# Will this change to a Trainium2 kernel pass its check?

The kernel runs 3 model parts in a row (bertb, ebf, cerebras) on the 8 cores of one Trainium2 chip. It is written with Tile and Bass and kept as a source tree under src/, which a build step joins into one file. The check builds it, runs it in the instruction-level simulator with the race detector on, and compares the outputs with a reference. The source before the change passes.

## The change

~~~diff
--- a/src/common/sems.py
+++ b/src/common/sems.py
@@ -14,7 +14,7 @@
     granted: object
     done: tuple
 ATT = ("sc", "mx", "nm", "rw", "rc", "st", "ex", "av", "mv")
-RX = ("mix0a", "mix0b", "mix0c", "key0", "key1", "val0", "val1", "hand", "seg2", "mix2a", "mix2b", "row2a", "row2b", "sum2a", "sum2b", "out0", "out1", "out2a", "out2b", "kv_free", "hand_free", "cer_free")
+RX = ("mix0a", "mix0b", "mix0c", "key", "val", "hand", "seg2", "mix2a", "mix2b", "row2a", "row2b", "sum2a", "sum2b", "out0", "out1", "out2a", "out2b", "kv_free", "hand_free", "cer_free")
 FIRST = ("pid", "wk", "wq", "wv", "x0", "x1", "x2", "x3", "x4", "vec", "row", "rows0", "xpad", "own", "bcast", "bcast0", "pbpad", "row1", "row2", "vec2", "xs2", "ebf_bias0", "ebf_bias1")
 def alloc(tc):
     new = tc.alloc_semaphore
--- a/src/ebf/attend.py
+++ b/src/ebf/attend.py
@@ -14,8 +14,8 @@
         k, y, t = self.k, self.y, self.k.t
         if pair:
             y.wait(k.nc.tensor, self.done["biased", 2 * pair - 1])
-        if pair in (0, 3):
-            k.nc.tensor.wait_ge(k.s.rx[f"key{pair // 3}"], 16)
+        if pair == 0:
+            k.nc.tensor.wait_ge(k.s.rx["key"], 16)
         for g in range(3):
             for h in (2 * pair, 2 * pair + 1):
                 rows = slice(64 * (h % 2), 64 * (h % 2) + 64)
@@ -58,8 +58,8 @@
         self.done["copy", h] = y.up("act", engine.copy(dst, self.turned(h))) if h % 2 else y.up("dve", engine.tensor_copy(dst, self.turned(h)))
     def product(self, h):
         k, y, t = self.k, self.y, self.k.t
-        if h in (0, 6):
-            k.nc.tensor.wait_ge(k.s.rx[f"val{h // 6}"], 16)
+        if h == 0:
+            k.nc.tensor.wait_ge(k.s.rx["val"], 16)
         y.wait(k.nc.tensor, self.done["copy", h], *([self.done["bank7"]] if h == 8 else []))
         pairs = [(t["probT"][:, h % 2, g, :], t["value_all"][:, 2 * (g % 3) + g // 3, HEAD * h : HEAD * h + HEAD]) for g in range(6)]
         self.done["product", h] = y.up("pe", accumulate(k.nc, k.arena.bank(6, 128, HEAD, HEAD * h), pairs))
--- a/src/ebf/gate.py
+++ b/src/ebf/gate.py
@@ -61,13 +61,17 @@
 def gains(k, y, scaled):
     nc, t = k.nc, k.t
     gain, bias = cols(t["vec"], column("ebf_g_s"), 12), cols(t["vec"], column("ebf_b_s"), 12)
-    y.wait(nc.vector, scaled)
-    y.wait(nc.scalar, scaled)
-    for c in range(7):
-        y.up("dve", nc.vector.tensor_scalar(t["uT"][:, c, :], t["cT"][:, c, :], gain[c], bias[c], ALU.mult, ALU.add))
-    for c in range(7, 12):
-        y.up("act", nc.scalar.activation(out=t["uT"][:, c, :], in_=t["cT"][:, c, :], func=ACT.Identity, bias=bias[c], scale=gain[c]))
-    return y.at("dve"), y.at("act")
+    for engine in (nc.vector, nc.gpsimd, nc.scalar):
+        y.wait(engine, scaled)
+    for c in range(12):
+        out, src = t["uT"][:, c, :], t["cT"][:, c, :]
+        if c < 7:
+            y.up("dve", nc.vector.tensor_scalar(out, src, gain[c], bias[c], ALU.mult, ALU.add))
+        elif c < 10:
+            y.up("pool", nc.gpsimd.tensor_scalar(out, src, gain[c], bias[c], ALU.mult, ALU.add))
+        else:
+            y.up("act", nc.scalar.activation(out=out, in_=src, func=ACT.Identity, bias=bias[c], scale=gain[c]))
+    return y.at("dve"), y.at("pool"), y.at("act")
 def edges(k, y, gained):
     t = k.t
     y.wait(k.nc.vector, *gained)
--- a/src/ebf/hand.py
+++ b/src/ebf/hand.py
@@ -4,7 +4,7 @@
 def norm_rows(k, n):
     nc, s, t = k.nc, k.s, k.t
     m, x = 32, t["y1"][0:32, :]
-    nc.gpsimd.wait_ge(s.tx, 112)
+    nc.gpsimd.wait_ge(s.tx, 80)
     nc.gpsimd.wait_ge(s.dve, n.dve)
     nc.gpsimd.wait_ge(s.act, n.act)
     exchange.gather(k, k.dram["y1_all"][:, :], x, "seg2", "R p f -> S (R p) f")
--- a/src/ebf/norm_in.py
+++ b/src/ebf/norm_in.py
@@ -2,20 +2,25 @@
 from src.common.mm import cols, halves
 from src.common.vec import column
 from src.ebf.config import EPS, LOC
-def emit(k, n):
+def emit(k, y):
     nc, s, t = k.nc, k.s, k.t
     x = t["y0b"][:]
-    nc.vector.wait_ge(s.dve, n.dve)
-    norm.stats(nc, s, n.dve, halves(x), t["stat"], LOC, 16, EPS, t["par"])
-    norm.apply(nc, s, n.dve + 4, n.pool + 1, t["xhat"][:], x, t["stat"], LOC, 16)
-    nc.tensor.wait_ge(s.dve, n.dve + 5)
+    y.wait(nc.vector, y.at("dve"))
+    norm.stats(nc, s, y.n.dve, halves(x), t["stat"], LOC, 16, EPS, t["par"])
+    norm.apply(nc, s, y.n.dve + 4, y.n.pool + 1, t["xhat"][:], x, t["stat"], LOC, 16)
+    y.add(dve=5, pool=1)
+    y.wait(nc.tensor, y.at("dve"))
     transpose.to_psum(nc, s, k.arena, t["xhat"], t["ident"], LOC, (0, 1))
-    nc.vector.wait_ge(s.pe, n.pe + 1)
-    nc.scalar.wait_ge(s.pe, n.pe + 2)
+    y.add(pe=2)
+    nc.vector.wait_ge(s.pe, y.n.pe - 1)
+    nc.scalar.wait_ge(s.pe, y.n.pe)
+    marks = []
     for out, g, b in (("haT", "ebf_g_a", "ebf_b_a"), ("hgT", "ebf_g_g", "ebf_b_g")):
         outs = [t[out][:, c, :] for c in range(6)]
         gain, bias = cols(t["vec"], column(g), 6), cols(t["vec"], column(b), 6)
         transpose.out_dve(nc, s, k.arena, outs, gain, bias, LOC, 0)
         transpose.out_act(nc, s, k.arena, outs, gain, bias, LOC, 1)
-    return n._replace(dve=n.dve + 11, pool=n.pool + 1, act=n.act + 6, pe=n.pe + 2)
+        y.add(dve=3, act=3)
+        marks.append((y.at("dve"), y.at("act")))
+    return marks
 
--- a/src/ebf/project.py
+++ b/src/ebf/project.py
@@ -2,70 +2,49 @@
 from src.common.mm import accumulate, cols, pair
 from src.common.types import ACT, ALU
 from src.common.vec import column
-from src.ebf.config import D, LOC, OWN, own
+from src.ebf.config import LOC, OWN, own
 from src.ebf.plan import B_V
-KEY_DONE = (2, 1, 3, 2, 5, 3)
-KEY_PE = (1, 2, 3, 5, 6, 7)
-VALUE_PE = (4, 8)
-def keys_values(k, n):
+def keys_values(k, y, turned):
     nc, s, t = k.nc, k.s, k.t
-    out, src = t["ha_own"][:, :, 0:OWN].rearrange("p c (g q) -> p c g q", g=3), t["haT"][:].rearrange("p c (g q) -> p c g q", g=3)
-    nc.vector.wait_ge(s.dve, n.dve - 3)
-    nc.vector.wait_ge(s.act, n.act - 3)
-    nc.vector.tensor_copy(out, src[:, :, :, 4:36]).then_inc(s.dve, 1)
     stream.arrived(nc.tensor, s, k.u["ebf_k"])
-    nc.tensor.wait_ge(s.dve, n.dve - 3)
-    nc.tensor.wait_ge(s.act, n.act - 3)
-    for half in range(2):
-        for m in range(3 * half, 3 * half + 3):
-            key(k, n, m)
-        value(k, n, half)
-    return n._replace(pe=n.pe + 8, dve=n.dve + 5, act=n.act + 4)
-def key(k, n, m):
-    nc, s, t = k.nc, k.s, k.t
+    y.wait(nc.tensor, *turned)
+    keys = []
+    for m in range(6):
+        keys.append(key(k, y, m, keys[m - 2] if m >= 2 else None))
+        if m == 0:
+            out, src = t["ha_own"][:, :, 0:OWN].rearrange("p c (g q) -> p c g q", g=3), t["haT"][:].rearrange("p c (g q) -> p c g q", g=3)
+            y.wait(nc.vector, *turned)
+            y.wait(nc.tensor, y.up("dve", nc.vector.tensor_copy(out, src[:, :, :, 4:36])))
+    stream.arrived(nc.tensor, s, k.u["ebf_v"])
+    nc.tensor.wait_ge(s.first["row1"], 48)
+    y.wait(nc.tensor, y.at("pool"))
+    return keys[4:], [value(k, y, b) for b in range(2)]
+def key(k, y, m, free):
+    nc, t = k.nc, k.t
     bias = cols(t["vec"], column("ebf_b_k"), 6)[m]
-    engine, count = (s.act, n.act) if m % 2 else (s.dve, n.dve)
-    ps, w = k.arena.bank(2 + m % 2, 128, OWN), k.u["ebf_k"].tensor
-    free = (engine, count + KEY_DONE[m - 2]) if m >= 2 else None
-    accumulate(nc, ps, [(w[:, c, 128 * m : 128 * m + 128], own(t["haT"][:, c, :])) for c in range(6)], after=free).then_inc(s.pe, 1)
-    dst = t["key_own"][:, m, :]
+    ps, w, dst = k.arena.bank(2 + m % 2, 128, OWN), k.u["ebf_k"].tensor, t["key_own"][:, m, :]
+    there = y.up("pe", accumulate(nc, ps, [(w[:, c, 128 * m : 128 * m + 128], own(t["haT"][:, c, :])) for c in range(6)], after=free))
+    y.wait(nc.scalar if m % 2 else nc.vector, there)
     if m % 2:
-        nc.scalar.wait_ge(s.pe, n.pe + KEY_PE[m])
-        nc.scalar.activation(out=dst, in_=ps, func=ACT.Identity, bias=bias).then_inc(s.act, 1)
-    else:
-        nc.vector.wait_ge(s.pe, n.pe + KEY_PE[m])
-        nc.vector.tensor_scalar(dst, ps, bias, None, ALU.add).then_inc(s.dve, 1)
-def value(k, n, b):
-    nc, s, t = k.nc, k.s, k.t
-    w = k.u["ebf_v"]
-    if b == 0:
-        stream.arrived(nc.tensor, s, w)
-        nc.tensor.wait_ge(s.first["row1"], 48)
-        nc.tensor.wait_ge(s.dve, n.dve + 1)
-        nc.tensor.wait_ge(s.pool, n.pool)
+        return y.up("act", nc.scalar.activation(out=dst, in_=ps, func=ACT.Identity, bias=bias))
+    return y.up("dve", nc.vector.tensor_scalar(dst, ps, bias, None, ALU.add))
+def value(k, y, b):
+    nc, t = k.nc, k.t
     ps, part = pair(k.arena, 6, 128)[:, b], slice(384 * b, 384 * b + 384)
     accumulate(nc, ps, [(t["ones"][:, 0:128], t["rows1"][:, B_V + 384 * b : B_V + 384 * b + 384])], stop=False)
-    accumulate(nc, ps, [(t["ha_own"][:, c, :], w.tensor[:, c, part]) for c in range(6)], start=False).then_inc(s.pe, 1)
+    there = y.up("pe", accumulate(nc, ps, [(t["ha_own"][:, c, :], k.u["ebf_v"].tensor[:, c, part]) for c in range(6)], start=False))
     dst, src = t["value_own"][:, part], pair(k.arena, 6, OWN)[:, b]
-    if b:
-        nc.scalar.wait_ge(s.pe, n.pe + VALUE_PE[b])
-        nc.scalar.copy(dst, src).then_inc(s.act, 1)
-    else:
-        nc.vector.wait_ge(s.pe, n.pe + VALUE_PE[b])
-        nc.vector.tensor_copy(dst, src).then_inc(s.dve, 1)
-def send(k, n):
-    nc, s, t = k.nc, k.s, k.t
-    nc.gpsimd.wait_ge(s.tx, 48)
+    y.wait(nc.scalar if b else nc.vector, there)
+    return y.up("act", nc.scalar.copy(dst, src)) if b else y.up("dve", nc.vector.tensor_copy(dst, src))
+def send(k, y, keys, values):
+    nc, t = k.nc, k.t
+    nc.gpsimd.wait_ge(k.s.tx, 48)
     exchange.granted(k, "kv_free")
-    for i in range(2):
-        nc.gpsimd.wait_ge(s.dve, n.dve - 2 + 2 * i)
-        nc.gpsimd.wait_ge(s.act, n.act - 3 + 2 * i)
-        part = slice(3 * i, 3 * i + 3)
-        to, mine = t["key_all"][:, :, part].rearrange("p r m q -> p r (m q)"), t["key_own"][:, part].rearrange("p m q -> p (m q)")
-        exchange.gather(k, to, mine, f"key{i}", "R p f -> S p R f")
-        nc.gpsimd.wait_ge(s.act if i else s.dve, n.act if i else n.dve - 1)
-        part = slice(384 * i, 384 * i + 384)
-        exchange.gather(k, t["value_all"][:, :, part], t["value_own"][:, part], f"val{i}", "R (g i) f -> S (R i) g f", g=6)
+    y.wait(nc.gpsimd, *keys)
+    to, mine = t["key_all"][:].rearrange("p r m q -> p r (m q)"), t["key_own"][:].rearrange("p m q -> p (m q)")
+    exchange.gather(k, to, mine, "key", "R p f -> S p R f")
+    y.wait(nc.gpsimd, *values)
+    exchange.gather(k, t["value_all"][:], t["value_own"][:], "val", "R (g i) f -> S (R i) g f", g=6)
 def queries(k, n):
     nc, s, t = k.nc, k.s, k.t
     w = k.u["ebf_q"]
--- a/src/schedule.py
+++ b/src/schedule.py
@@ -77,7 +77,7 @@
     nc.sync.wait_ge(s.tx, 48)
     upto = [u.name for u in units].index("ebf_out0") + 1
     stream.load(nc, s, units[2:upto])
-    nc.sync.wait_ge(s.rx["val1"], 16)
+    nc.sync.wait_ge(s.tx, 80)
     stream.load(nc, s, units[upto:])
     flow.run(x1_pads)
     n = norms.norm_m1(k, y.n, bertb_plan.AFTER["down", 1, 23])
@@ -99,17 +99,19 @@
     k.nc.sync.wait_ge(k.s.rx["mix0a"], 16)
     step(10, 11)
 def ebf(k, n, pid):
-    n = norm_in.emit(k, n)
-    n = ebf_project.keys_values(k, n)
-    keys = n.dve
-    ebf_project.send(k, n)
+    y = Tally(k, n)
+    h_a, h_g = norm_in.emit(k, y)
+    keys, values = ebf_project.keys_values(k, y, h_a)
+    ready = y.n.dve
+    ebf_project.send(k, y, keys, values)
+    n = y.n
     n = norms.norm_m0(k, n, bertb_plan.PE_END)
     normed = n.dve
     y = Tally(k, n)
     taps.merge(k, y, 0, 4)
     n = taps.prob_rows(k, y.n)
     rows = k.s.pool, n.pool
-    y = Tally(k, gate.up(k, n, keys, normed))
+    y = Tally(k, gate.up(k, n, ready, normed))
     scaled = gate.scale(k, y)
     y.n = ebf_project.queries(k, y.n)
     queries = y.at("act")
~~~

## Review

The change merges the key and value gathers, moves tx counts and re-orders PE waits. To start: which lines of src/ name tx, key0, val0, key1, val1, key_done or the gathers?

~~~text
$ grep -rnE 's\.tx|key[01]"|val[01]"|\.gather\(|"tx"|norm_in|ebf_project|KEY_DONE|keys_values|gate\.(up|scale|gains)|gains\(|rx\[' src
src/ebf/hand.py:7:    nc.gpsimd.wait_ge(s.tx, 112)
src/ebf/hand.py:10:    exchange.gather(k, k.dram["y1_all"][:, :], x, "seg2", "R p f -> S (R p) f")
src/ebf/hand.py:29:    exchange.gather(k, to, mine, "hand", "R p f -> S p R f")
src/ebf/project.py:7:KEY_DONE = (2, 1, 3, 2, 5, 3)
src/ebf/project.py:10:def keys_values(k, n):
src/ebf/project.py:29:    free = (engine, count + KEY_DONE[m - 2]) if m >= 2 else None
src/ebf/project.py:58:    nc.gpsimd.wait_ge(s.tx, 48)
src/ebf/project.py:65:        exchange.gather(k, to, mine, f"key{i}", "R p f -> S p R f")
src/ebf/project.py:68:        exchange.gather(k, t["value_all"][:, :, part], t["value_own"][:, part], f"val{i}", "R (g i) f -> S (R i) g f", g=6)
src/ebf/gate.py:61:def gains(k, y, scaled):
src/ebf/attend.py:18:            k.nc.tensor.wait_ge(k.s.rx[f"key{pair // 3}"], 16)
src/ebf/attend.py:62:            k.nc.tensor.wait_ge(k.s.rx[f"val{h // 6}"], 16)
src/schedule.py:18:from src.ebf import gate, hand, merge, mlp, norm_in, taps
src/schedule.py:22:from src.ebf import project as ebf_project
src/schedule.py:77:    nc.sync.wait_ge(s.tx, 48)
src/schedule.py:80:    nc.sync.wait_ge(s.rx["val1"], 16)
src/schedule.py:99:    k.nc.sync.wait_ge(k.s.rx["mix0a"], 16)
src/schedule.py:102:    n = norm_in.emit(k, n)
src/schedule.py:103:    n = ebf_project.keys_values(k, n)
src/schedule.py:105:    ebf_project.send(k, n)
src/schedule.py:112:    y = Tally(k, gate.up(k, n, keys, normed))
src/schedule.py:113:    scaled = gate.scale(k, y)
src/schedule.py:114:    y.n = ebf_project.queries(k, y.n)
src/schedule.py:116:    gained = gate.gains(k, y, scaled)
src/common/exchange.py:5:    k.nc.gpsimd.remote_dma_broadcast_einops(out, in_, remote_sem=k.s.rx[sem], local_sem=k.s.tx, rearrange=pattern)
src/common/exchange.py:7:    k.nc.gpsimd.remote_dma_broadcast_einops(out, in_, remote_sem=k.s.rx[sem], local_sem=k.s.tx, repeat=pattern, sizes=sizes or None)
src/common/exchange.py:13:    k.nc.gpsimd.remote_sem_update_broadcast(remote_sem=k.s.rx[sem], local_sem=k.s.granted)
src/common/exchange.py:15:    k.nc.gpsimd.wait_ge(k.s.rx[sem], ARRIVED)
src/common/exchange.py:24:                out_ap=out, in_ap=in_, remote_sem=k.s.rx[sem], local_sem=k.s.sent, pid=to.pnc, routing_id=to.rid, dma_engine_mask=mask
src/common/exchange.py:31:            k.nc.gpsimd.wait_ge(k.s.rx[sem], count * sum(engines(r) for r in range(N_CORE)))
src/common/exchange.py:40:    k.nc.gpsimd.wait_ge(k.s.tx, ARRIVED * broadcasts)
src/common/sems.py:17:RX = ("mix0a", "mix0b", "mix0c", "key0", "key1", "val0", "val1", "hand", "seg2", "mix2a", "mix2b", "row2a", "row2b", "sum2a", "sum2b", "out0", "out1", "out2a", "out2b", "kv_free", "hand_free", "cer_free")
src/common/sems.py:30:        tx=new("tx"),
src/cerebras/mlp.py:19:    nc.vector.wait_ge(s.rx["row2" + "ab"[i]], 16)
src/cerebras/mlp.py:99:    nc.tensor.wait_ge(s.rx["sum2" + "ab"[i]], 16)
src/cerebras/project.py:18:    nc.tensor.wait_ge(s.rx["hand"], 16)
src/cerebras/project.py:20:    nc.vector.wait_ge(s.rx["hand"], 16)
src/cerebras/attend.py:39:        exchange.gather(k, t["mix_all"][:, :, part], t["mix_own"][:, part], sem, "R p f -> S p R f")
src/cerebras/load.py:37:    k.nc.sync.wait_ge(k.s.rx["seg2"], 16)
src/cerebras/out.py:16:        nc.tensor.wait_ge(s.rx["mix2a" if i == 0 else "mix2b"], 16)
(42 lines in all)
~~~

The list shows tx waits at project.py 58, schedule.py 77, hand.py 7 and an absolute count helper at exchange.py 40. What do exchange.py lines 1 to 60 wait on and with which counts?

~~~text
$ cat -n src/common/exchange.py | sed -n '1,60p'
1	from concourse import replica_groups as groups
2	N_CORE = 8
3	ARRIVED = 16
4	def scatter(k, out, in_, sem, pattern):
5	    k.nc.gpsimd.remote_dma_broadcast_einops(out, in_, remote_sem=k.s.rx[sem], local_sem=k.s.tx, rearrange=pattern)
6	def gather(k, out, in_, sem, pattern, **sizes):
7	    k.nc.gpsimd.remote_dma_broadcast_einops(out, in_, remote_sem=k.s.rx[sem], local_sem=k.s.tx, repeat=pattern, sizes=sizes or None)
8	def grant(k, sem, pe=0, dve=0):
9	    if pe:
10	        k.nc.gpsimd.wait_ge(k.s.pe, pe)
11	    if dve:
12	        k.nc.gpsimd.wait_ge(k.s.dve, dve)
13	    k.nc.gpsimd.remote_sem_update_broadcast(remote_sem=k.s.rx[sem], local_sem=k.s.granted)
14	def granted(k, sem):
15	    k.nc.gpsimd.wait_ge(k.s.rx[sem], ARRIVED)
16	def arms(k):
17	    for arm in k.nc.gpsimd.switch_core_id(n=128):
18	        rank = arm.logical % N_CORE
19	        phys = groups.logical_to_physical_core_id(arm.logical - rank)
20	        to = type(arm.pa).from_phys(phys)
21	        mask = groups.get_dma_mask_from_physical(arm.pa.phys, phys)
22	        def send(out, in_, sem):
23	            k.nc.gpsimd.remote_dma(
24	                out_ap=out, in_ap=in_, remote_sem=k.s.rx[sem], local_sem=k.s.sent, pid=to.pnc, routing_id=to.rid, dma_engine_mask=mask
25	            )
26	        yield rank, send
27	def collect(k, sem, count, done, buffer):
28	    k.nc.gpsimd.clobber_nop([k.nc.gpsimd.lower_ap(buffer[:])])
29	    for arm in k.nc.gpsimd.switch_core_id(n=128):
30	        if arm.logical % N_CORE == 0:
31	            k.nc.gpsimd.wait_ge(k.s.rx[sem], count * sum(engines(r) for r in range(N_CORE)))
32	    k.nc.gpsimd.nop().then_inc(done, 1)
33	def close(k, n, done):
34	    for sem, count in ((k.s.pe, n.pe), (k.s.act, n.act), (k.s.dve, n.dve)):
35	        k.nc.gpsimd.wait_ge(sem, count)
36	    k.nc.gpsimd.nop().then_inc(done, 1)
37	def leave(k, broadcasts, sends):
38	    for arm in k.nc.gpsimd.switch_core_id(n=128):
39	        k.nc.gpsimd.wait_ge(k.s.sent, engines(arm.logical % N_CORE) * sends)
40	    k.nc.gpsimd.wait_ge(k.s.tx, ARRIVED * broadcasts)
41	    k.nc.gpsimd.wait_ge(k.s.granted, ARRIVED * 3)
42	def engines(rank):
43	    return 16 if rank < 4 else 8
~~~

The list places the schedule callers in schedule.py. In what order do the stages and sync loads stand?

~~~text
$ cat -n src/schedule.py | sed -n '24,103p'
24	    nc = tc.nc
25	    with ExitStack() as stack:
26	        arena = A.Arena(nc, stack)
27	        t = consts.tensors(arena) | bertb_plan.tensors(arena) | ebf_plan.tensors(arena)
28	        early, late = t | cer_plan.early(arena), cer_plan.tensors(arena)
29	        t = early | late
30	        shapes = {"y0": [1280, 768], "y1": [768, 768], "y1_all": [256, 768], "xpad": [264, 768], "pbpad": [12, ebf_plan.PB]}
31	        dram = {name: nc.dram_tensor(f"{name}_rows", shape, BF16) for name, shape in shapes.items()}
32	        k = Kernel(nc, sems.alloc(tc), t, {}, arena, ins, dram, {})
33	        d0, d1 = k.s.done
34	        first = [x[:] for x in early.values()] + [arena.psum[:]] + [dram[x][:] for x in ("y1", "y1_all", "xpad", "pbpad")]
35	        with tc.tile_critical(name="bertb_ebf", done={(d0, 1): [dram["y0"][:]], (d0, 2): first}):
36	            first_loads(k)
37	            pid = consts.index(k)
38	            k.u.update(stream.place(arena, bertb_plan.units(ins) + ebf_plan.units(ins, dram["pbpad"], pid) + cer_plan.units(ins, pid)))
39	            first += [u.tensor[:] for u in k.u.values()]
40	            n = bertb(k, pid)
41	            n = ebf(k, n, pid)
42	        store(nc, tc, pid, [(outs[0][:, :], dram["y0"][:, :])])
43	        last = [x[:] for name, x in late.items() if name != "y2_all0"] + [t[name][:] for name in cer_plan.FROM_BEFORE]
44	        last += [u.tensor[:] for u in k.u.values() if u.name.startswith("cerebras")] + [arena.psum[:], dram["y1_all"][:]]
45	        with tc.tile_critical(name="cerebras", done={(d1, 1): [dram["y1"][:]], (d1, 2): [t["y2_all0"][:]], (d1, 3): last}):
46	            cerebras(k, n, pid)
47	        pairs = [(outs[2][128 * i : 128 * i + 128, :], t[f"y2_all{i}"][:]) for i in range(2)]
48	        store(nc, tc, pid, [(outs[1][:, :], dram["y1"][:, :])] + pairs)
49	def first_loads(k):
50	    consts.load_id(k.nc, k.s, k.t)
51	    load.first(k)
52	def bertb(k, pid):
53	    nc, s, t = k.nc, k.s, k.t
54	    n = consts.emit(nc, s, Counts(), k.arena, t)
55	    k.regs["half"] = consts.parity(k, n)
56	    early_loads(k, pid)
57	    n = project.frames(k, n)
58	    n = project.emit(k, n)
59	    n = project.half_of_b(k, n)
60	    nc.gpsimd.remote_dma_hostgen_rebase()
61	    y = Tally(k, n)
62	    queries = y.at("pool")
63	    ffn.pads(k, y)
64	    flow = ffn.Flow(k, y, y.at("pool"))
65	    mix.send_segs(k, y)
66	    mix.send_a(k)
67	    attend_order.emit(k, y, queries, flow.beside())
68	    tables.load(k, tables.GELU)
69	    flow.turn(1)
70	    mix.send_b(k)
71	    exchange.grant(k, "kv_free", pe=bertb_plan.AFTER["turn", 1, 0])
72	    x1_pads, rows1 = ffn.late_pads(k, y)
73	    load.late_sync(k)
74	    units = [u for u in k.u.values() if 0 < u.after <= ebf_plan.PE_PROJECT]
75	    stream.load(nc, s, units[:2])
76	    ebf_load.rows(k, rows1[1])
77	    nc.sync.wait_ge(s.tx, 48)
78	    upto = [u.name for u in units].index("ebf_out0") + 1
79	    stream.load(nc, s, units[2:upto])
80	    nc.sync.wait_ge(s.rx["val1"], 16)
81	    stream.load(nc, s, units[upto:])
82	    flow.run(x1_pads)
83	    n = norms.norm_m1(k, y.n, bertb_plan.AFTER["down", 1, 23])
84	    return taps.select(k, n)
85	def early_loads(k, pid):
86	    early = [u for u in k.u.values() if not u.after]
87	    step = lambda lo, hi: stream.load(k.nc, k.s, early[lo:hi])
88	    step(0, 4)
89	    load.rows_sync(k)
90	    load.own_sync(k, pid)
91	    step(4, 6)
92	    vec.load(k.nc, k.s, k.ins, k.t["vec_rows"], 0, 12)
93	    step(6, 8)
94	    vec.load(k.nc, k.s, k.ins, k.t["vec_rows"], 12, None)
95	    cer_load.columns(k, pid)
96	    load.own_last(k, pid)
97	    step(8, 10)
98	    ebf_load.position_bias(k)
99	    k.nc.sync.wait_ge(k.s.rx["mix0a"], 16)
100	    step(10, 11)
101	def ebf(k, n, pid):
102	    n = norm_in.emit(k, n)
103	    n = ebf_project.keys_values(k, n)
~~~

The list places the ebf stages from schedule.py line 101 on. Which stages follow the send, and how are gained marks used?

~~~text
$ cat -n src/schedule.py | sed -n '101,180p'
101	def ebf(k, n, pid):
102	    n = norm_in.emit(k, n)
103	    n = ebf_project.keys_values(k, n)
104	    keys = n.dve
105	    ebf_project.send(k, n)
106	    n = norms.norm_m0(k, n, bertb_plan.PE_END)
107	    normed = n.dve
108	    y = Tally(k, n)
109	    taps.merge(k, y, 0, 4)
110	    n = taps.prob_rows(k, y.n)
111	    rows = k.s.pool, n.pool
112	    y = Tally(k, gate.up(k, n, keys, normed))
113	    scaled = gate.scale(k, y)
114	    y.n = ebf_project.queries(k, y.n)
115	    queries = y.at("act")
116	    gained = gate.gains(k, y, scaled)
117	    attention = ebf_attend.Attention(k, y, rows)
118	    attention.begin(queries, scaled)
119	    taps.late_pads(k, y, gained)
120	    attention.run(gate.edges(k, y, gained))
121	    exchange.grant(k, "hand_free", dve=y.n.dve)
122	    output.send(k, y.n)
123	    y.n = cer_load.zero(k, y.n)
124	    cer_load.rows(k, y.n, pid)
125	    stream.load(k.nc, k.s, [u for u in k.u.values() if u.after > ebf_plan.PE_PROJECT])
126	    merge.project(k, y)
127	    n = merge.emit(k, y.n)
128	    n = fold.bias_column(k, n)
129	    column = n.dve
130	    n = mlp.norm_m(k, n)
131	    normed = n.dve
132	    n = fold.keys_queries(k, n, column, 3)
133	    n = mlp.turn(k, n, normed)
134	    before_up = n
135	    mlp.up(k, n, n.dve)
136	    n = fold.weights(k, n, "kq", ebf_plan.PE_NORM_M + 1)
137	    n = mlp.down(k, before_up._replace(dve=n.dve))
138	    n = hand.norm_rows(k, n)
139	    normed = n.dve
140	    n = fold.values(k, n, 1)
141	    n = hand.send(k, n, normed)
142	    n = fold.weights(k, n, "v", ebf_plan.PE_HAND + 1)
143	    exchange.grant(k, "cer_free", dve=n.dve)
144	    ebf_output.send(k, n)
145	    exchange.collect(k, "out0", output.SENDS, k.s.done[0], k.dram["y0"])
146	    exchange.close(k, n, k.s.done[0])
147	    return n
148	def cerebras(k, n, pid):
149	    n = cer_load.masks(k, n)
150	    cer_load.residual(k, pid)
151	    n = cer_project.emit(k, n)
152	    n = cer_attend.emit(k, n)
153	    n = cer_out.emit(k, n)
154	    n = cer_mlp.emit(k, n)
155	    exchange.collect(k, "out1", ebf_output.SENDS, k.s.done[1], k.dram["y1"])
156	    for i in range(2):
157	        n = cer_mlp.total(k, n, i)
158	        cer_output.send(k, n, i)
159	        exchange.collect(k, "out2" + "ab"[i], 1, k.s.done[1], k.t[f"y2_all{i}"])
160	    exchange.leave(k, 15, output.SENDS + ebf_output.SENDS + 2)
161	def store(nc, tc, pid, pairs):
162	    with tc.If(pid == 0):
163	        for out, src in pairs:
164	            nc.sync.dma_start(out=out, in_=src)
~~~

Schedule.py line 160 still passes 15 broadcasts to leave, whose line 40 waits tx 16 times that. That opens a count hazard. Other hazards are the sync loads now behind tx 80 and the pool gains. The list shows broadcasts through exchange helpers. Which lines call granted or other exchange helpers?

~~~text
$ grep -rnE 'exchange\.' src
src/ebf/output.py:6:    for rank, to_rank0 in exchange.arms(k):
src/ebf/hand.py:10:    exchange.gather(k, k.dram["y1_all"][:, :], x, "seg2", "R p f -> S (R p) f")
src/ebf/hand.py:26:    exchange.granted(k, "hand_free")
src/ebf/hand.py:29:    exchange.gather(k, to, mine, "hand", "R p f -> S p R f")
src/ebf/project.py:59:    exchange.granted(k, "kv_free")
src/ebf/project.py:65:        exchange.gather(k, to, mine, f"key{i}", "R p f -> S p R f")
src/ebf/project.py:68:        exchange.gather(k, t["value_all"][:, :, part], t["value_own"][:, part], f"val{i}", "R (g i) f -> S (R i) g f", g=6)
src/schedule.py:71:    exchange.grant(k, "kv_free", pe=bertb_plan.AFTER["turn", 1, 0])
src/schedule.py:121:    exchange.grant(k, "hand_free", dve=y.n.dve)
src/schedule.py:143:    exchange.grant(k, "cer_free", dve=n.dve)
src/schedule.py:145:    exchange.collect(k, "out0", output.SENDS, k.s.done[0], k.dram["y0"])
src/schedule.py:146:    exchange.close(k, n, k.s.done[0])
src/schedule.py:155:    exchange.collect(k, "out1", ebf_output.SENDS, k.s.done[1], k.dram["y1"])
src/schedule.py:159:        exchange.collect(k, "out2" + "ab"[i], 1, k.s.done[1], k.t[f"y2_all{i}"])
src/schedule.py:160:    exchange.leave(k, 15, output.SENDS + ebf_output.SENDS + 2)
src/cerebras/output.py:6:    for rank, to_rank0 in exchange.arms(k):
src/cerebras/mlp.py:79:    exchange.scatter(k, t["sum_all"][:, :, i, :], t["part"][:, i, :], "sum2" + "ab"[i], "R p (S c) -> S p R c")
src/cerebras/attend.py:36:    exchange.granted(k, "cer_free")
src/cerebras/attend.py:39:        exchange.gather(k, t["mix_all"][:, :, part], t["mix_own"][:, part], sem, "R p f -> S p R f")
src/cerebras/out.py:25:        exchange.gather(k, t["row_all"][:, :, i, :].bitcast(F32), t["row_own"][:, i, :].bitcast(F32), "row2" + "ab"[i], "R p f -> S p R f")
src/bertb/mix.py:20:    exchange.scatter(k, k.t["recv"][rows, :, cols], k.t["send"][rows, :, cols], sem, "R p S f -> S p R f")
src/bertb/output.py:6:    for rank, to_rank0 in exchange.arms(k):
~~~

Tx totals depend on how often each helper is called. How many scatters does bertb/mix.py issue?

~~~text
$ cat -n src/bertb/mix.py | sed -n '1,50p'
1	from src.bertb.config import LOC, SEG0
2	from src.bertb.project import windows
3	from src.common import exchange
4	def send_segs(k, y):
5	    nc, s, t = k.nc, k.s, k.t
6	    nc.gpsimd.wait_ge(s.att["mv"], 2)
7	    y.wait(nc.gpsimd, y.at("pool"))
8	    segs = windows(t["mixa"], 0, 40).rearrange("p (g r) q -> p g r q", g=3)
9	    read = y.up("pool", nc.gpsimd.tensor_copy(t["send"][0:64, :, 64:].rearrange("p r (g q) -> p g r q", g=3), segs))
10	    nc.gpsimd.wait_ge(s.att["mv"], 3)
11	    y.wait(nc.gpsimd, read)
12	    scatter(k, slice(0, 128), slice(64, LOC), "mix0a")
13	def send_a(k):
14	    k.nc.gpsimd.wait_ge(k.s.att["mv"], 4)
15	    scatter(k, slice(0, 64), slice(0, 64), "mix0b")
16	def send_b(k):
17	    k.nc.gpsimd.wait_ge(k.s.att["mv"], 5)
18	    scatter(k, slice(64, 128), slice(0, 64), "mix0c")
19	def scatter(k, rows, cols, sem):
20	    exchange.scatter(k, k.t["recv"][rows, :, cols], k.t["send"][rows, :, cols], sem, "R p S f -> S p R f")
~~~

The cerebras attend gather stands at lines 36 to 39. How many times does it run?

~~~text
$ cat -n src/cerebras/attend.py | sed -n '1,50p'
1	from src.cerebras.config import T
2	from src.common import exchange, softmax
3	from src.common.mm import accumulate
4	from src.common.types import ALU
5	TILES = ((0, 0), (1, 0), (0, 1))
6	MASKS = (0, 2, 1)
7	def emit(k, n):
8	    nc, s, t = k.nc, k.s, k.t
9	    soft = lambda c: t["soft"][:, c : c + 1]
10	    nc.tensor.wait_ge(s.dve, n.dve)
11	    nc.tensor.wait_ge(s.act, n.act)
12	    for u, (a, i) in enumerate(TILES):
13	        q = (t["qa2"], t["qb2"])[a][:, 128 * i : 128 * i + 128]
14	        accumulate(nc, k.arena.bank(u, 128, T), [(t["ident"][:], t["mask"][:, MASKS[u], :]), (q, t["kc"][:, a, :])]).then_inc(s.pe, 1)
15	        nc.vector.wait_ge(s.pe, n.pe + u + 1)
16	        softmax.neg_max(nc, soft(u), k.arena.bank(u, 128, T), s.dve)
17	        nc.scalar.wait_ge(s.dve, n.dve + u + 1)
18	        softmax.exponential(nc, t["prob2"][:, u, :], k.arena.bank(u, 128, T), soft(u), soft(3 + u), s.act)
19	    for u, (a, _) in enumerate(TILES):
20	        nc.vector.wait_ge(s.act, n.act + u + 1)
21	        nc.vector.reciprocal(soft(3 + u), soft(3 + u)).then_inc(s.dve, 1)
22	        nc.vector.wait_ge(s.dve, n.dve + 4 + 2 * u)
23	        nc.vector.tensor_scalar(t["prob2"][:, u, :], t["prob2"][:, u, :], soft(3 + u), None, ALU.mult).then_inc(s.dve, 1)
24	        nc.tensor.wait_ge(s.dve, n.dve + 5 + 2 * u)
25	        for i in range(2):
26	            op = nc.tensor.transpose(k.arena.bank16(5 + u, 128, 128, 128 * i), t["prob2"][:, u, 128 * i : 128 * i + 128], t["ident"][:])
27	        op.then_inc(s.pe, 1)
28	        nc.scalar.wait_ge(s.pe, n.pe + 4 + u)
29	        nc.scalar.copy(t["prob2T"][:, u].rearrange("p i q -> p (i q)"), k.arena.bank16(5 + u, 128, T)).then_inc(s.act, 1)
30	    for u, (a, _) in enumerate(TILES):
31	        nc.tensor.wait_ge(s.act, n.act + 4 + u)
32	        values = lambda i: t["vc"][:, i, 128 * a : 128 * a + 128]
33	        accumulate(nc, k.arena.bank(u, 128, 128), [(values(i), t["prob2T"][:, u, i, :]) for i in range(2)]).then_inc(s.pe, 1)
34	        nc.vector.wait_ge(s.pe, n.pe + 7 + u)
35	        nc.vector.tensor_copy(t["mix_own"][:, 128 * u : 128 * u + 128], k.arena.bank(u, 128, 128)).then_inc(s.dve, 1)
36	    exchange.granted(k, "cer_free")
37	    for part, sem, dve in ((slice(0, 256), "mix2a", 11), (slice(256, 384), "mix2b", 12)):
38	        nc.gpsimd.wait_ge(s.dve, n.dve + dve)
39	        exchange.gather(k, t["mix_all"][:, :, part], t["mix_own"][:, part], sem, "R p f -> S p R f")
40	    return n._replace(pe=n.pe + 9, dve=n.dve + 12, act=n.act + 6)
~~~

The row2 gather stands in cerebras/out.py line 25. How many times does it run?

~~~text
$ cat -n src/cerebras/out.py | sed -n '1,40p'
1	from src.cerebras.config import COLS, head_a
2	from src.cerebras.plan import B_O
3	from src.common import exchange, stream, tables
4	from src.common.mm import accumulate, warm
5	from src.common.types import F32
6	def emit(k, n):
7	    nc, s, t = k.nc, k.s, k.t
8	    w = k.u["cerebras_o"]
9	    bank = lambda i: k.arena.bank(3 + i, 128, COLS)
10	    nc.tensor.wait_ge(s.first["xs2"], 16)
11	    for i in range(2):
12	        accumulate(nc, bank(i), [(t["ident"][:], t["xs2"][:, i, :]), (t["ones"][:, 0:128], t["rows2"][:, B_O : B_O + COLS])], stop=False)
13	    stream.arrived(nc.tensor, s, w)
14	    warm(k, 7, 7)
15	    for i in range(2):
16	        nc.tensor.wait_ge(s.rx["mix2a" if i == 0 else "mix2b"], 16)
17	        heads = [(t["mix_all"][:, 2 * j + i, 128:256], w.tensor[:, 3 * j + 1, :]) for j in range(4)]
18	        heads += [(t["mix_all"][:, r, 256 * i : 256 * i + 128], w.tensor[:, head_a(r), :]) for r in range(8)]
19	        accumulate(nc, bank(i), heads, start=False).then_inc(s.pe, 1)
20	        nc.vector.wait_ge(s.pe, n.pe + i + 1)
21	        nc.vector.bn_stats(out=t["row_own"][:, i, COLS:].bitcast(F32), in_=bank(i)).then_inc(s.dve, 1)
22	        nc.scalar.wait_ge(s.dve, n.dve + i + 1)
23	        nc.scalar.copy(t["row_own"][:, i, 0:COLS], bank(i)).then_inc(s.act, 1)
24	        nc.gpsimd.wait_ge(s.act, n.act + i + 1)
25	        exchange.gather(k, t["row_all"][:, :, i, :].bitcast(F32), t["row_own"][:, i, :].bitcast(F32), "row2" + "ab"[i], "R p f -> S p R f")
26	    tables.load(k, tables.GELU)
27	    return n._replace(pe=n.pe + 2, dve=n.dve + 2, act=n.act + 2)
~~~

The gains move three columns to the pool engine. What do gate.py lines 1 to 80 read and write around them?

~~~text
$ cat -n src/ebf/gate.py | sed -n '1,80p'
1	from src.common import hidden, stream
2	from src.common.mm import accumulate, cols
3	from src.common.types import ACT, ALU
4	from src.common.vec import column
5	from src.ebf.config import CH, EPS, LOC
6	ORDER = tuple(range(12, 24)) + tuple(range(12))
7	SUM_AT, VAR_AT = 13, 20
8	def up(k, n, ready, bank4):
9	    nc, s, t = k.nc, k.s, k.t
10	    bias = cols(t["vec"], column("ebf_b_in"), 24)
11	    for i, h in enumerate(ORDER):
12	        if i == SUM_AT:
13	            sum_channels(k, n, bank4)
14	            center(k, n)
15	        if i == VAR_AT:
16	            variance(k, n)
17	        w = k.u[f"ebf_in{h // 6}"]
18	        if h % 6 == 0:
19	            stream.arrived(nc.tensor, s, w)
20	        if i < 4:
21	            nc.tensor.wait_ge(s.dve, ready)
22	            nc.tensor.wait_ge(s.act, n.act)
23	        ps, free = k.arena.bank(i % 4, 128, LOC), (s.act, n.act + i - 3) if i >= 4 else None
24	        weights = lambda c: w.tensor[:, c, 128 * (h % 6) : 128 * (h % 6) + 128]
25	        dst = t["uT"][:, h - 12, :] if h >= 12 else t["aT"][:, h, :]
26	        pairs, pe = [(weights(c), t["hgT"][:, c, :]) for c in range(6)], n.pe + i + 1 + (i >= SUM_AT) + (i >= VAR_AT)
27	        hidden.chunk(k, ps, pairs, free, pe, dst, ACT.Gelu_apprx_tanh, bias[h])
28	    return n._replace(pe=n.pe + 26, act=n.act + 24, dve=n.dve + 5, pool=n.pool + 1)
29	def sum_channels(k, n, bank4):
30	    k.nc.tensor.wait_ge(k.s.act, n.act + 12)
31	    k.nc.tensor.wait_ge(k.s.dve, bank4)
32	    ones = k.t["ones"][:, 0:128]
33	    accumulate(k.nc, k.arena.bank(4, 128, LOC), [(ones, k.t["uT"][:, c, :]) for c in range(12)]).then_inc(k.s.pe, 1)
34	def everywhere(stat):
35	    return stat.unsqueeze(1).broadcast_to([128, 12, LOC])
36	def center(k, n):
37	    nc, s, t = k.nc, k.s, k.t
38	    nc.vector.wait_ge(s.pe, n.pe + SUM_AT + 1)
39	    nc.vector.tensor_scalar(t["mean_g"][:], k.arena.bank(4, 128, LOC), 1.0 / CH, None, ALU.mult).then_inc(s.dve, 1)
40	    nc.vector.wait_ge(s.dve, n.dve + 1)
41	    nc.vector.tensor_tensor(t["cT"][:], t["uT"][:], everywhere(t["mean_g"][:]), ALU.subtract).then_inc(s.dve, 1)
42	    nc.vector.wait_ge(s.dve, n.dve + 2)
43	    nc.vector.tensor_tensor(t["sq"][:], t["cT"][:], t["cT"][:], ALU.mult).then_inc(s.dve, 1)
44	def variance(k, n):
45	    nc, s, t = k.nc, k.s, k.t
46	    nc.tensor.wait_ge(s.dve, n.dve + 3)
47	    var = k.arena.bank(5, LOC, 1)
48	    accumulate(nc, var, [(t["sq"][:, c, :], t["ones"][:, 0:1]) for c in range(12)]).then_inc(s.pe, 1)
49	    nc.vector.wait_ge(s.pe, n.pe + VAR_AT + 2)
50	    nc.vector.tensor_scalar(t["var_g"][:, 0:1], var, 1.0 / CH, EPS, ALU.mult, ALU.add).then_inc(s.dve, 1)
51	    nc.gpsimd.wait_ge(s.dve, n.dve + 4)
52	    nc.gpsimd.tensor_tensor(t["var_g"][:, 1:2], t["var_g"][:, 0:1], t["par"][0:LOC, 4:5], ALU.pow).then_inc(s.pool, 1)
53	    nc.vector.wait_ge(s.pool, n.pool + 1)
54	    nc.vector.tensor_scalar(t["diag_g"][:], t["ident"][0:LOC, 0:LOC], t["var_g"][:, 1:2], None, ALU.mult).then_inc(s.dve, 1)
55	def scale(k, y):
56	    nc, t = k.nc, k.t
57	    y.wait(nc.tensor, y.at("dve"))
58	    rstd = k.arena.bank(4, 128, LOC)
59	    y.wait(nc.vector, y.up("pe", accumulate(nc, rstd, [(t["ones_f"][0:LOC, :], t["diag_g"][:])])))
60	    return y.up("dve", nc.vector.tensor_tensor(t["cT"][:], t["cT"][:], everywhere(rstd), ALU.mult))
61	def gains(k, y, scaled):
62	    nc, t = k.nc, k.t
63	    gain, bias = cols(t["vec"], column("ebf_g_s"), 12), cols(t["vec"], column("ebf_b_s"), 12)
64	    y.wait(nc.vector, scaled)
65	    y.wait(nc.scalar, scaled)
66	    for c in range(7):
67	        y.up("dve", nc.vector.tensor_scalar(t["uT"][:, c, :], t["cT"][:, c, :], gain[c], bias[c], ALU.mult, ALU.add))
68	    for c in range(7, 12):
69	        y.up("act", nc.scalar.activation(out=t["uT"][:, c, :], in_=t["cT"][:, c, :], func=ACT.Identity, bias=bias[c], scale=gain[c]))
70	    return y.at("dve"), y.at("act")
71	def edges(k, y, gained):
72	    t = k.t
73	    y.wait(k.nc.vector, *gained)
74	    for side, edge in ((2, slice(0, 4)), (3, slice(LOC - 4, LOC))):
75	        y.up("dve", k.nc.vector.tensor_scalar(t["uT"][:, :, edge], t["uT"][:, :, edge], t["par"][:, side : side + 1], None, ALU.mult))
76	    return y.at("dve")
~~~

Tx 112 falls to 80 in hand.py. What does the file gather after that wait?

~~~text
$ cat -n src/ebf/hand.py | sed -n '1,34p'
1	from src.common import exchange, norm
2	from src.common.mm import halves, warm
3	from src.ebf.config import EPS
4	def norm_rows(k, n):
5	    nc, s, t = k.nc, k.s, k.t
6	    m, x = 32, t["y1"][0:32, :]
7	    nc.gpsimd.wait_ge(s.tx, 112)
8	    nc.gpsimd.wait_ge(s.dve, n.dve)
9	    nc.gpsimd.wait_ge(s.act, n.act)
10	    exchange.gather(k, k.dram["y1_all"][:, :], x, "seg2", "R p f -> S (R p) f")
11	    nc.vector.wait_ge(s.dve, n.dve)
12	    nc.vector.wait_ge(s.act, n.act)
13	    norm.stats(nc, s, n.dve, halves(x), t["stat"], m, 0, EPS, t["par"])
14	    norm.apply(nc, s, n.dve + 4, n.pool + 1, t["xhat3"][:], x, t["stat"], m, 0)
15	    return n._replace(dve=n.dve + 5, pool=n.pool + 1)
16	def send(k, n, dve):
17	    nc, s, t = k.nc, k.s, k.t
18	    m = 32
19	    nc.tensor.wait_ge(s.dve, dve)
20	    for c in range(6):
21	        op = nc.tensor.transpose(k.arena.bank16(0, 128, m, m * c), t["xhat3"][:, 128 * c : 128 * c + 128], t["ident"][0:m, 0:m])
22	    op.then_inc(s.pe, 1)
23	    warm(k, 2, 14)
24	    nc.vector.wait_ge(s.pe, n.pe + 1)
25	    nc.vector.tensor_copy(t["hand_own"][:].rearrange("p c q -> p (c q)"), k.arena.bank16(0, 128, 6 * m)).then_inc(s.dve, 1)
26	    exchange.granted(k, "hand_free")
27	    nc.gpsimd.wait_ge(s.dve, n.dve + 1)
28	    to, mine = t["hand_all"][:].rearrange("p r c q -> p r (c q)"), t["hand_own"][:].rearrange("p c q -> p (c q)")
29	    exchange.gather(k, to, mine, "hand", "R p f -> S p R f")
30	    return n._replace(dve=n.dve + 1, pe=n.pe + 1)
~~~

Under the printed helpers tx receives three mix scatters, the changed key and val gathers, two mix2 gathers, two row2 gathers, seg2 and hand. The grep placed the sum2 scatter at line 79 but does not show how often it runs. How often do lines 56 to 100 run it?

~~~text
$ cat -n src/cerebras/mlp.py | sed -n '56,105p'
56	def down(k, n, i):
57	    nc, s, t = k.nc, k.s, k.t
58	    pe, act, dve = n.pe + PE["down"][i], n.act + ACT_AT["down"][i], n.dve + DVE["down"][i]
59	    nc.tensor.wait_ge(s.act, n.act + ACT_AT["up"][i] + 6)
60	    for b in range(2):
61	        stream.arrived(nc.tensor, s, k.u[f"cerebras_down{b}"])
62	    hid = lambda h: t["hid4T"][:, h, 128 * i : 128 * i + 128]
63	    for j in range(4):
64	        if j == 3:
65	            nc.tensor.wait_ge(s.dve, dve + 1)
66	        elif j == 0 and i:
67	            nc.tensor.wait_ge(s.dve, dve)
68	        w, ps = k.u[f"cerebras_down{j // 2}"].tensor, k.arena.bank(DOWN[j], 128, 384)
69	        accumulate(nc, ps, [(hid(h), w[:, h, 384 * (j % 2) : 384 * (j % 2) + 384]) for h in range(6)]).then_inc(s.pe, 1)
70	        dst = t["part"][:, i, 384 * j : 384 * j + 384]
71	        if j % 2:
72	            nc.scalar.wait_ge(s.pe, pe + j + 1)
73	            nc.scalar.copy(dst, ps).then_inc(s.act, 1)
74	        else:
75	            nc.vector.wait_ge(s.pe, pe + j + 1)
76	            nc.vector.tensor_copy(dst, ps).then_inc(s.dve, 1)
77	    nc.gpsimd.wait_ge(s.dve, dve + 2)
78	    nc.gpsimd.wait_ge(s.act, act + 2)
79	    exchange.scatter(k, t["sum_all"][:, :, i, :], t["part"][:, i, :], "sum2" + "ab"[i], "R p (S c) -> S p R c")
80	def emit(k, n):
81	    normed(k, n, 0)
82	    warm(k, 1, 10)
83	    turn(k, n, 0)
84	    normed(k, n, 1)
85	    up(k, n, 0)
86	    turn(k, n, 1)
87	    down(k, n, 0)
88	    up(k, n, 1)
89	    down(k, n, 1)
90	    return n._replace(pe=n.pe + END["pe"], act=n.act + END["act"], dve=n.dve + END["dve"], pool=n.pool + END["pool"])
91	def total(k, n, i):
92	    nc, s, t = k.nc, k.s, k.t
93	    ps = k.arena.bank(6 + i, 128, COLS)
94	    nc.tensor.wait_ge(s.dve, n.dve)
95	    nc.tensor.wait_ge(s.act, n.act)
96	    bias = (t["ones"][:, 0:128], t["rows2"][:, B_DOWN : B_DOWN + COLS])
97	    accumulate(nc, ps, [(t["ident"][:], t["row_own"][:, i, 0:COLS]), bias], stop=False)
98	    warm(k, 1, 2)
99	    nc.tensor.wait_ge(s.rx["sum2" + "ab"[i]], 16)
100	    accumulate(nc, ps, [(t["ident"][:], t["sum_all"][:, r, i, :]) for r in range(8)], start=False).then_inc(s.pe, 1)
101	    nc.vector.wait_ge(s.pe, n.pe + 1)
102	    nc.vector.tensor_copy(t["y2"][0:64, i, :], ps[0:64]).then_inc(s.dve, 1)
103	    nc.scalar.wait_ge(s.pe, n.pe + 1)
104	    nc.scalar.copy(t["y2"][64:128, i, :], ps[64:128]).then_inc(s.act, 1)
105	    return n._replace(pe=n.pe + 1, dve=n.dve + 1, act=n.act + 1)
~~~

Down runs twice at lines 87 and 89, so sum2 scatters twice, giving a changed total of thirteen broadcasts. The changed gains lean on gained marks. What do taps functions do with gained and pool counts?

~~~text
$ grep -rnE 'def |gpsimd|wait|pool|uT' src/ebf/taps.py
5:def query_bias(k, y):
7:    y.wait(k.nc.vector, y.at("dve"))
9:def gate(k, y, lo, hi):
11:def merge(k, y, lo, hi):
14:        y.wait(k.nc.vector, y.up("dve", k.nc.vector.tensor_scalar(mid, mid, 1.0, None, ALU.add)))
16:def select(k, n):
17:    k.nc.gpsimd.memset(k.t["ones_f"][:], 1.0).then_inc(k.s.pool, 1)
19:        k.nc.gpsimd.memset(k.t[name][..., first:], 0.0).then_inc(k.s.pool, 1)
20:    k.nc.gpsimd.wait_ge(k.s.pool, n.pool + 4)
21:    k.nc.gpsimd.tensor_copy(k.t["sel"][:, 0:OWN].rearrange("p (g q) -> p g q", g=3), own(k.t["ident"][0:LOC, 0:LOC])).then_inc(k.s.pool, 1)
22:    return n._replace(pool=n.pool + 5)
23:def prob_rows(k, n):
24:    k.nc.gpsimd.wait_ge(k.s.pool, n.pool)
25:    k.nc.gpsimd.wait_ge(k.s.pe, PE_GATE + 12)
26:    k.nc.gpsimd.memset(k.t["prob"][96:128], 0.0).then_inc(k.s.pool, 1)
27:    k.nc.gpsimd.wait_ge(k.s.pool, n.pool + 1)
28:    return n._replace(pool=n.pool + 1)
29:def late_pads(k, y, gained):
30:    y.wait(k.nc.gpsimd, *gained)
32:        y.up("pool", k.nc.gpsimd.memset(k.t[name][:, :, OWN:], 0.0))
33:def diagonals(k, y, out, first, taps, chunks):
~~~

Does the changed kernel stop at the final tx wait of leave?

## Verdict

1. The change turns four gathers (key0, val0, key1, val1) into two. The tx wait in hand.py 7 falls from 112 to 80, and the wait for rx["val1"] at 16 in schedule.py 80 becomes one for tx at 80, but schedule.py 160 keeps leave(k, 15, ...), and exchange.py 40 then waits for tx 16 * 15 = 240.
2. Old broadcasts: mix 3, key and value 4, seg2 1, hand 1, mix2 2, row2 2, sum2 2, a total of 15. New total: 13. At 16 each, likely from ARRIVED and the old check passing, tx ends at 208. GpSimd waits for ever.
3. Sync loads: tx 80 needs mix (3) plus key and value (2). The seg2 gather stands behind the same wait on gpsimd, so it cannot supply the count.
4. Pool gains wait for scaled; edges and late_pads wait for the returned pool mark.
5. Left open: the exact local increment. It does not outweigh step 2: deadlock.

Forecast: deadlock.

## The check

~~~text
tile_stack_bertb_ebf_cerebras.py: 49 modules, 2308 lines
E   concourse.bass_interp.DeadlockException: Deadlock detected!
Core 6 deadlocked waiting for Sem97 (barrier_Pool_Activation_PE_DVE_SP_release), sem=0 is_ge 1 in I-7123
Core 6 deadlocked waiting for Sem97 (barrier_Pool_Activation_PE_DVE_SP_release), sem=0 is_ge 1 in I-7121
Core 6 deadlocked waiting for Sem97 (barrier_Pool_Activation_PE_DVE_SP_release), sem=0 is_ge 1 in I-7125
Core 6 deadlocked waiting for Sem165 (tx), sem=208 is_ge 240 in I-6768
Core 6 deadlocked waiting for Sem97 (barrier_Pool_Activation_PE_DVE_SP_release), sem=0 is_ge 1 in I-7127
(cores stuck: [0, 1, 2, 3, 4, 5, 6, 7]; every core's waits and its program are in check.log)
1 failed
~~~

## Finding the cause

The run did stop at that wait: core 6 holds tx at 208 against 240. This settles the local increment at 16 for each of 13 broadcasts. Does a leave count of 13 let the whole check pass?

The message names a wait for tx at 240 on core 6, where tx stands at 208, and all eight cores are stuck. The wait is exchange.py line 40, 16 times the count that schedule.py passes to exchange.leave, which is 15. The change replaced the four gathers key0, val0, key1 and val1 in project.py by two, key and val. The broadcasts are now 3 mix, 2 key and value, 1 seg2, 1 hand, 2 mix2, 2 row2 and 2 sum2, 13 in all, and 16 * 13 = 208. No later broadcast follows, so GpSimd never leaves, and the waits on the barrier release semaphore likely follow from that. The change lowered 112 to 80 in hand.py but left the count of leave at 15.

~~~diff
--- a/src/schedule.py
+++ b/src/schedule.py
@@ -159,7 +159,7 @@
         n = cer_mlp.total(k, n, i)
         cer_output.send(k, n, i)
         exchange.collect(k, "out2" + "ab"[i], 1, k.s.done[1], k.t[f"y2_all{i}"])
-    exchange.leave(k, 15, output.SENDS + ebf_output.SENDS + 2)
+    exchange.leave(k, 13, output.SENDS + ebf_output.SENDS + 2)
 def store(nc, tc, pid, pairs):
     with tc.If(pid == 0):
         for out, src in pairs:
~~~

The tx wait becomes 208, which the 13 broadcasts reach, so the cores leave and the check likely passes. The merged gathers and the pool gains stay. A fault in the comparison of outputs or in the race detector's end report would still be new.

~~~text
tile_stack_bertb_ebf_cerebras.py: 49 modules, 2308 lines
Relative error of output 0 in the simulator: 3.541e-03
Relative error of output 1 in the simulator: 5.656e-03
Relative error of output 2 in the simulator: 6.472e-03
1 passed
~~~

## Why

The change replaced the four gathers key0, val0, key1 and val1 in src/ebf/project.py by two, key and val, whose local semaphore is tx. exchange.leave in src/schedule.py kept its count of 15, so line 40 of src/common/exchange.py still waited for tx at 16 * 15 = 240. The run stopped with all eight cores stuck, and its message for core 6 shows tx at 208, which is 16 * 13 for the thirteen broadcasts left. Changing 15 to 13, and nothing else, made the check pass.

In these runs the kernel passed where the count given to exchange.leave equalled the number of broadcasts on tx, 15 before the change and 13 after the repair, and deadlocked where it exceeded that number by two.

Read before the verdict: src/common/exchange.py:1-60, src/schedule.py:24-103, src/schedule.py:101-180, src/bertb/mix.py:1-50, src/cerebras/attend.py:1-50, src/cerebras/out.py:1-40, src/ebf/gate.py:1-80, src/ebf/hand.py:1-34, src/cerebras/mlp.py:56-105.
